# Will this change to a Trainium2 kernel pass its check?

The kernel runs 3 model parts in a row (unet, rnnt, qwen05) on the 8 cores of one Trainium2 chip. It is written with Tile and Bass and kept as a source tree under src/, which a build step joins into one file. The check builds it, runs it in the instruction-level simulator with the race detector on, and compares the outputs with a reference. The source before the change passes.

## The change

~~~diff
--- a/src/common/exchange.py
+++ b/src/common/exchange.py
@@ -1,12 +1,14 @@
+from src.common.order import behind
 from src.common.shapes import CORES
 ALL = [list(range(CORES))]
-def gather(k, dst, src, pattern, stream="main", **sizes):
-    _send(k, dst, src, stream, sizes, repeat=pattern)
+def gather(k, dst, src, pattern, stream="main", after=None, **sizes):
+    _send(k, dst, src, stream, sizes, after, repeat=pattern)
 def scatter(k, dst, src, pattern, stream="main", **sizes):
-    _send(k, dst, src, stream, sizes, rearrange=pattern)
-def _send(k, dst, src, stream, sizes, **word):
+    _send(k, dst, src, stream, sizes, None, rearrange=pattern)
+def _send(k, dst, src, stream, sizes, after, **word):
     with k.tc.collective(replica_groups=ALL, shared_outs=[dst], sems=1, stream=stream) as cc:
         (recv,) = cc.sems
         inc = cc.remote_dma_broadcast_einops(dst, src, remote_sem=recv, sizes=sizes or None, **word)
+        behind(k, cc.last_trigger.ins, after)
         cc.wait_inc(recv, inc, acquire=[dst])
 
--- a/src/common/output.py
+++ b/src/common/output.py
@@ -1,5 +1,4 @@
 from src.common.exchange import gather
-from src.common.order import queued
 from src.common.shapes import BF16, CORES, P, RUN
 class Rows:
     def __init__(self, k, n, part, own, ch):
@@ -11,12 +10,11 @@
         for t in range(tiles):
             k.nc.tensor.transpose(ps[:, t, :], y[:, t, :], k.consts.ident[:])
         k.nc.vector.tensor_copy(self.rows[:], ps[:].rearrange("p t c -> p (t c)"))
-    def send(self):
+    def send(self, after=None):
         self.every = self.k.nc.dram_tensor(self.name, [self.own // RUN, CORES, RUN, self.ch], BF16)
-        gather(self.k, self.every[:, :, :, :], self.rows[:], "R (i s) c -> S i R s c", stream="rows", s=RUN)
-    def store(self, engine, after=None):
+        gather(self.k, self.every[:, :, :, :], self.rows[:], "R (i s) c -> S i R s c", stream="rows", after=after, s=RUN)
+    def store(self, engine):
         first = self.own * CORES * int(self.part or 0)
         out = self.k.outs[self.n][first : first + self.own * CORES, :].rearrange("(i r s) c -> i r s c", r=CORES, s=RUN)
-        dma = engine.dma_start(out=out, in_=self.every[:, :, :, :])
-        queued(self.k, dma.ins, after)
+        engine.dma_start(out=out, in_=self.every[:, :, :, :])
 
--- a/src/qwen/attention.py
+++ b/src/qwen/attention.py
@@ -18,14 +18,14 @@
         self.mix, self.p, self.tot, self.pt = k.sb(f"q_mix{h}", [P, PER, OWN], BF16), {}, {}, {}
     def scores(self, i, g):
         k, nc, h, part = self.k, self.k.nc, self.h, slice(g * D, g * D + D)
-        w, ps = h * EACH + i, k.ps("qs_ps", [ROWS, WINDOWS, CORES, RUN], bank=4 + g)
+        w, ps = h * EACH + i, k.ps("qs_ps", [ROWS, WINDOWS, CORES, RUN], bank=4 - 2 * i + g)
         heads = self.q[part, i].rearrange("p m s -> p (m s)")
         for b in range(h + 1):
             n = EACH if b < h else i + 1
             nc.tensor.matmul(ps[:, b * EACH : b * EACH + n], lhsT=heads, rhs=self.keys[b][part, :n], start=b == 0, stop=False, skip_group_check=True)
         nc.tensor.matmul(ps[:, w], lhsT=self.spread, rhs=self.mask, start=False, stop=True, skip_group_check=True)
-        self.p[i, g] = k.sb(f"qp{g}", [ROWS, WINDOWS * P], BF16)
-        self.tot[i, g] = exponents(k, "qw", ps[:, : w + 1].rearrange("q i r s -> q (i r s)"), self.p[i, g][:, : (w + 1) * P], g)
+        self.p[i, g] = k.sb(f"qp{h}{i}{g}", [ROWS, WINDOWS * P], BF16)
+        self.tot[i, g] = exponents(k, "qw", ps[:, : w + 1].rearrange("q i r s -> q (i r s)"), self.p[i, g][:, : (w + 1) * P], f"{i}{g}")
     def turned(self, i, g):
         k = self.k
         k.nc.vector.reciprocal(out=self.tot[i, g][:], in_=self.tot[i, g][:])
@@ -46,11 +46,14 @@
         for i in range(EACH):
             for g in range(GROUPS):
                 self.scores(i, g)
-            yield
+        yield
+        for i in range(EACH):
             for g in range(GROUPS):
                 self.turned(i, g)
+            if i:
+                self.mixed(i - 1)
             yield
-            self.mixed(i)
+        self.mixed(EACH - 1)
         yield
 def add_attention(k, l, h, x, mix, name):
     nc, out = k.nc, k.sb(name, [P, TILES, OWN], F32)
--- a/src/qwen/feed.py
+++ b/src/qwen/feed.py
@@ -3,11 +3,11 @@
 from src.common.norm import over_rows, over_tiles
 from src.common.shapes import ACT, ALU, BF16, CORES, F32, P
 from src.qwen.config import OWN, TILES, TOKENS, UNIT_TILES
-from src.qwen.project import row_factor
+from src.qwen.project import row_factor, squares_summed
 def spread_rows(k, l, h, x, vec):
     nc, xg, out = k.nc, k.sb(f"q_xg{h}", [P, TILES, OWN], F32), k.sb(f"q_h{h}", [P, TILES, OWN], BF16)
     nc.gpsimd.tensor_tensor(out=xg[:], in0=x[:], in1=over_rows(vec["g_m", l], OWN), op=ALU.mult)
-    factor = row_factor(k, h, x, bank=5)
+    factor = row_factor(k, h, squares_summed(k, h, x, bank=5))
     nc.vector.tensor_tensor(out=out[:], in0=xg[:], in1=over_tiles(factor[:], TILES), op=ALU.mult)
     every = k.sb(f"h_all{h}", [P, CORES, TILES * OWN], BF16)
     gather(k, every[:], out[:].rearrange("p t n -> p (t n)"), "R p f -> S p R f", stream=f"rows_of_{h}")
@@ -26,7 +26,7 @@
         nc.vector.tensor_tensor(out=hid[:size, m, :], in0=gate[:size], in1=flat[:, 1], op=ALU.mult)
         if m == 0:
             k.stream.window(f"units{l}{h}", mm)
-        yield
+        yield mm
 def shares(k, l, h, hid):
     nc, w = k.nc, k.stream[f"qwen_down{l}"]
     part = k.sb(f"part{h}", [P, CORES, TILES * OWN], BF16)
--- a/src/qwen/layer.py
+++ b/src/qwen/layer.py
@@ -7,7 +7,7 @@
 from src.qwen.rows import first_rows, result
 class Qwen:
     def __init__(self, k, pid):
-        self.k, self.x, self.queries, self.every, self.sent, self.parts = k, [None] * HALVES, {}, {}, {}, {}
+        self.k, self.x, self.queries, self.every, self.sent, self.parts, self.first = k, [None] * HALVES, {}, {}, {}, {}, {}
         self.tables = load.Tables(k, pid)
         self.keys, self.values = ([[None] * HALVES for _ in range(LAYERS)] for _ in range(2))
     def prepare(self):
@@ -16,7 +16,9 @@
     def begin(self, h, y1):
         self.x[h] = first_rows(self.k, h, y1)
     def project(self, l, h):
-        self.queries[h], self.every[h] = project_half(self.k, l, h, self.x[h], self.vec, self.tables)
+        if l:
+            self.settle(h)
+        self.queries[h], self.every[h] = yield from project_half(self.k, l, h, self.x[h], self.vec, self.tables)
     def attend(self, l, h):
         k, q, every = self.k, self.queries[h], self.every[h]
         self.keys[l][h], self.values[l][h], first = every, *value_tiles(k, h, every)
@@ -27,9 +29,14 @@
         yield
         self.sent[h] = spread_rows(k, l, h, self.x[h], self.vec)
         yield
+    def side(self, l, h):
+        yield from self.project(l, h)
+        yield from self.attend(l, h)
     def feed(self, l, h):
         hid = self.k.sb(f"hid{h}", [P, len(UNIT_TILES), TOKENS], BF16)
-        yield from units(self.k, l, h, self.sent[h], hid)
+        for mm in units(self.k, l, h, self.sent[h], hid):
+            self.first.setdefault(f"units{l}{h}", mm)
+            yield
         self.parts[h] = yield from shares(self.k, l, h, hid)
     def settle(self, h):
         self.x[h] = add_shares(self.k, h, self.x[h], self.parts[h], f"q_xa{h}")
--- a/src/qwen/plan.py
+++ b/src/qwen/plan.py
@@ -6,11 +6,13 @@
     ITEMS += [(f"{name}{h}", size) for name, size in (
         ("q_xa", 896), ("q_xb", 896), ("q_xg", 896), ("q_sq", 448), ("q_v", 128), ("q_y", 128), ("q_t", 128), ("q_h", 448),
         ("kv_t", 256), ("kv_b", 128), ("k_cos", 128), ("k_sin", 128), ("kv_send", 128), ("kv_all", 1024), ("v_keys", 512),
-        ("q_q", 448), ("q_mix", 448), ("q_pair", 256), ("h_all", 3584), ("hid", 2560), ("qp", 1024), ("qpt", 896), ("qw_max", 32), ("qw_sum", 32), ("gate", 1024), ("rows1", 1280))]
+        ("q_q", 448), ("q_mix", 448), ("q_pair", 256), ("h_all", 3584), ("hid", 2560), ("qp", 1024), ("qpt", 896), ("qw_max0", 32), ("qw_sum0", 32), ("qw_max1", 32), ("qw_sum1", 32), ("gate", 1024), ("rows1", 1280))]
 ITEMS += [("q_f", 896), ("q_b", 448), ("q_cos", 896), ("q_sin", 896)]
 PLAN = lay(*SHARED, [(f"{name}{h}", 3584) for h in range(2) for name in ("part", "parts")]) | lay(*REST, ITEMS)
 for h in range(2):
     PLAN[f"q_out{h}"] = PLAN[f"q_h{h}"]
     PLAN[f"rows2{h}"] = PLAN[f"h_all{h}"]
     PLAN[f"v_flat{h}"] = PLAN[f"q_xg{h}"]
+    for g in range(2):
+        PLAN[f"qp{h}0{g}"], PLAN[f"qp{h}1{g}"] = PLAN[f"qp{g}"], PLAN[f"hid{h}"] + 1024 * g
 
--- a/src/qwen/project.py
+++ b/src/qwen/project.py
@@ -3,13 +3,14 @@
 from src.common.norm import column_sums, over_rows, over_tiles, rsqrt
 from src.common.shapes import ACT, ALU, BF16, CORES, D, F32, P
 from src.qwen.config import CH, EACH, EPS, OWN, PER, RUN, TILES
-def row_factor(k, h, x, bank):
-    nc, sq = k.nc, k.sb(f"q_sq{h}", [P, TILES, OWN], BF16)
-    nc.scalar.activation(out=sq[:], in_=x[:], func=ACT.Square)
-    tot = column_sums(k, "rms_ps", sq, bank)
+def squares_summed(k, h, x, bank):
+    sq = k.sb(f"q_sq{h}", [P, TILES, OWN], BF16)
+    k.nc.scalar.activation(out=sq[:], in_=x[:], func=ACT.Square)
+    return column_sums(k, "rms_ps", sq, bank)
+def row_factor(k, h, tot):
     v, y, t = (k.sb(f"{n}{h}", [P, OWN], F32) for n in ("q_v", "q_y", "q_t"))
-    nc.vector.tensor_scalar(out=v[:], in0=tot[:], scalar1=1.0 / CH, scalar2=EPS, op0=ALU.mult, op1=ALU.add)
-    rsqrt(nc, y[:], v[:], t[:])
+    k.nc.vector.tensor_scalar(out=v[:], in0=tot[:], scalar1=1.0 / CH, scalar2=EPS, op0=ALU.mult, op1=ALU.add)
+    rsqrt(k.nc, y[:], v[:], t[:])
     return y
 def rotate(k, names, x, trig, rot, ps, out, like):
     nc, n = k.nc, x.shape[1]
@@ -18,15 +19,12 @@
     nc.gpsimd.tensor_tensor(out=a[:], in0=x, in1=over_tiles(trig[:, 0], n), op=ALU.mult)
     nc.vector.tensor_tensor(out=b[:], in0=ps, in1=over_tiles(trig[:, 1], n), op=ALU.mult)
     nc.vector.tensor_tensor(out=out, in0=like(a[:]), in1=like(b[:]), op=ALU.add)
-def keys_values(k, l, h, xg, factor, vec, trig, rot):
+def keys_values(k, l, h, ps, factor, vec, trig, rot):
     nc = k.nc
-    ps = k.ps("kv_ps", [P, 2, OWN], bank=5)
-    for n, name in enumerate("kv"):
-        project(nc, ps[:, n, :], k.stream[f"qwen_{name}{l}"], 0, xg)
     t, b, send = k.sb(f"kv_t{h}", [P, 2, OWN], F32), k.sb(f"kv_b{h}", [P, 1, OWN], BF16), k.sb(f"kv_send{h}", [P, 2, OWN], BF16)
     nc.vector.tensor_tensor(out=t[:], in0=ps[:], in1=over_tiles(factor[:], 2), op=ALU.mult)
     nc.vector.tensor_scalar(out=b[:, 0, :], in0=t[:, 0, :], scalar1=vec["b_k", l], scalar2=None, op0=ALU.add)
-    nc.vector.tensor_scalar(out=send[:, 1, :], in0=t[:, 1, :], scalar1=vec["b_v", l], scalar2=None, op0=ALU.add)
+    nc.scalar.activation(out=send[:, 1, :], in_=t[:, 1, :], func=ACT.Identity, bias=vec["b_v", l], scale=1.0)
     rot_ps = k.ps("krot_ps", [P, 1, OWN], bank=6)
     rotate(k, (f"k_cos{h}", f"k_sin{h}"), b[:], trig[:, 0:2], rot, rot_ps[:], send[:, 0:1, :], lambda v: v)
     every = k.sb(f"kv_all{h}", [P, CORES, 2 * OWN], BF16)
@@ -38,12 +36,9 @@
         n = tiles.stop - tiles.start
         k.nc.vector.tensor_tensor(out=f[out, odd : 7 : 2, :], in0=ps[src, tiles, :], in1=over_tiles(factor[src, :], n), op=ALU.mult)
     return f
-def queries(k, l, h, xg, factor, vec, trig, rot):
-    nc, ps = k.nc, k.ps("q_ps", [P, TILES, OWN], bank=7)
-    for m in range(TILES):
-        project(nc, ps[:, m, :], k.stream[f"qwen_q{l}"], m, xg)
+def queries(k, l, h, ps, factor, vec, trig, rot):
     f, b, q = pair_heads(k, ps, factor), k.sb("q_b", [P, PER, OWN], BF16), k.sb(f"q_q{h}", [P, EACH, PER, RUN], BF16)
-    nc.vector.tensor_tensor(out=b[:], in0=f[:], in1=over_rows(vec["b_q", l], OWN), op=ALU.add)
+    k.nc.vector.tensor_tensor(out=b[:], in0=f[:], in1=over_rows(vec["b_q", l], OWN), op=ALU.add)
     rot_ps = k.ps("qrot_ps", [P, PER, OWN], bank=6)
     rotate(k, ("q_cos", "q_sin"), b[:], trig[:, 2:4], rot, rot_ps[:], q[:].rearrange("p i m s -> p m i s"),
            lambda v: v.rearrange("p m (i s) -> p m i s", i=EACH))
@@ -51,8 +46,18 @@
 def project_half(k, l, h, x, vec, tables):
     xg = k.sb(f"q_xg{h}", [P, TILES, OWN], BF16)
     k.nc.vector.tensor_tensor(out=xg[:], in0=x[:], in1=over_rows(vec["g_a", l], OWN), op=ALU.mult)
-    factor = row_factor(k, h, x, bank=7)
+    kv_ps, q_ps = k.ps("kv_ps", [P, 2, OWN], bank=5), k.ps("q_ps", [P, TILES, OWN], bank=7)
+    for n, name in enumerate("kv"):
+        project(k.nc, kv_ps[:, n, :], k.stream[f"qwen_{name}{l}"], 0, xg)
+    tot = squares_summed(k, h, x, bank=6)
+    for m in range(TILES):
+        project(k.nc, q_ps[:, m, :], k.stream[f"qwen_q{l}"], m, xg)
+    factor = row_factor(k, h, tot)
+    yield
     trig = tables.trig[:, :, h * OWN : (h + 1) * OWN]
-    every = keys_values(k, l, h, xg, factor, vec, trig, tables.rot)
-    return queries(k, l, h, xg, factor, vec, trig, tables.rot), every
+    every = keys_values(k, l, h, kv_ps, factor, vec, trig, tables.rot)
+    yield
+    q = queries(k, l, h, q_ps, factor, vec, trig, tables.rot)
+    yield
+    return q, every
 
--- a/src/schedule.py
+++ b/src/schedule.py
@@ -10,6 +10,7 @@
 from src.unet.load import loads as unet_loads
 from src.windows import WINDOWS
 A, B = 0, 1
+WOVEN = "sm sm sm smm sm sm sm sm s"
 def run(k):
     pid = k.nc.partition_id()
     k.stream = Stream(k, unet_loads(k.ins) + rnnt_loads(k.ins) + qwen_loads(k.ins), WINDOWS)
@@ -28,29 +29,22 @@
         rows0.send()
         through(rnnt.finish(A))
         qwen.begin(A, rnnt.y1[A])
-        qwen.project(0, A)
+        through(qwen.project(0, A))
         rnnt.steps(2, 4)
         weave(qwen.attend(0, A), rnnt.finish(B), "ms ms ms ms mmm")
         qwen.begin(B, rnnt.y1[B])
-        qwen.project(0, B)
         rows0.store(k.nc.sync)
-        weave(qwen.feed(0, A), qwen.attend(0, B), "mmm s m s m s m s m s")
+        weave(qwen.feed(0, A), qwen.side(0, B), WOVEN)
         for rows in rnnt.rows:
-            rows.send()
-        qwen.settle(A)
-        qwen.project(1, A)
-        weave(qwen.feed(0, B), qwen.attend(1, A), "mm s m s m s m s m s m s")
+            rows.send(after=qwen.first["units00"])
+        weave(qwen.feed(0, B), qwen.side(1, A), WOVEN)
         for rows in rnnt.rows:
             rows.store(k.nc.sync)
-        qwen.settle(B)
-        qwen.project(1, B)
-        weave(qwen.feed(1, A), qwen.attend(1, B), "mmm s m s m s m s m s")
+        weave(qwen.feed(1, A), qwen.side(1, B), WOVEN)
         qwen.settle(A)
         ends = [qwen.result(A)]
-        chain = qwen.feed(1, B)
-        next(chain)
-        ends[0].send()
-        through(chain)
+        through(qwen.feed(1, B))
+        ends[0].send(after=qwen.first["units11"])
         ends[0].store(k.nc.sync)
         qwen.settle(B)
         ends.append(qwen.result(B))
~~~

## Review

The change moves the projections into generators, renames the qp tiles, and moves PSUM banks. The first question is how src/schedule.py orders the feeds, the attention sides and the row sends before the change.

~~~text
$ cat -n src/schedule.py | sed -n '1,58p'
1	from src.common.consts import Consts
2	from src.common.order import by_hand
3	from src.common.stream import Stream
4	from src.common.weave import through, weave
5	from src.qwen.layer import Qwen
6	from src.qwen.load import loads as qwen_loads
7	from src.rnnt.layer import Rnnt
8	from src.rnnt.load import loads as rnnt_loads
9	from src.unet.layer import Unet
10	from src.unet.load import loads as unet_loads
11	from src.windows import WINDOWS
12	A, B = 0, 1
13	def run(k):
14	    pid = k.nc.partition_id()
15	    k.stream = Stream(k, unet_loads(k.ins) + rnnt_loads(k.ins) + qwen_loads(k.ins), WINDOWS)
16	    with by_hand(k):
17	        k.consts = Consts(k)
18	        unet, rnnt, qwen = Unet(k, pid), Rnnt(k, pid), Qwen(k, pid)
19	        unet.begin()
20	        unet.prepare()
21	        unet.first()
22	        rnnt.prepare()
23	        qwen.prepare()
24	        y0, rows0 = unet.run()
25	        rnnt.begin(y0)
26	        rnnt.steps(0, 2)
27	        rows0.turn(y0)
28	        rows0.send()
29	        through(rnnt.finish(A))
30	        qwen.begin(A, rnnt.y1[A])
31	        qwen.project(0, A)
32	        rnnt.steps(2, 4)
33	        weave(qwen.attend(0, A), rnnt.finish(B), "ms ms ms ms mmm")
34	        qwen.begin(B, rnnt.y1[B])
35	        qwen.project(0, B)
36	        rows0.store(k.nc.sync)
37	        weave(qwen.feed(0, A), qwen.attend(0, B), "mmm s m s m s m s m s")
38	        for rows in rnnt.rows:
39	            rows.send()
40	        qwen.settle(A)
41	        qwen.project(1, A)
42	        weave(qwen.feed(0, B), qwen.attend(1, A), "mm s m s m s m s m s m s")
43	        for rows in rnnt.rows:
44	            rows.store(k.nc.sync)
45	        qwen.settle(B)
46	        qwen.project(1, B)
47	        weave(qwen.feed(1, A), qwen.attend(1, B), "mmm s m s m s m s m s")
48	        qwen.settle(A)
49	        ends = [qwen.result(A)]
50	        chain = qwen.feed(1, B)
51	        next(chain)
52	        ends[0].send()
53	        through(chain)
54	        ends[0].store(k.nc.sync)
55	        qwen.settle(B)
56	        ends.append(qwen.result(B))
57	        ends[1].send()
58	        ends[1].store(k.nc.scalar)
~~~

The diff edits src/qwen/plan.py. The question here is at which sizes and in which order the qwen items are laid, so that the offsets of qp, hid and the softmax tiles can be worked out.

~~~text
$ cat -n src/qwen/plan.py | sed -n '1,15p'
1	from src.common.arena import ACTS, lay
2	SHARED = ACTS[0], ACTS[0] + 14976
3	REST = SHARED[1], ACTS[1]
4	ITEMS = []
5	for h in range(2):
6	    ITEMS += [(f"{name}{h}", size) for name, size in (
7	        ("q_xa", 896), ("q_xb", 896), ("q_xg", 896), ("q_sq", 448), ("q_v", 128), ("q_y", 128), ("q_t", 128), ("q_h", 448),
8	        ("kv_t", 256), ("kv_b", 128), ("k_cos", 128), ("k_sin", 128), ("kv_send", 128), ("kv_all", 1024), ("v_keys", 512),
9	        ("q_q", 448), ("q_mix", 448), ("q_pair", 256), ("h_all", 3584), ("hid", 2560), ("qp", 1024), ("qpt", 896), ("qw_max", 32), ("qw_sum", 32), ("gate", 1024), ("rows1", 1280))]
10	ITEMS += [("q_f", 896), ("q_b", 448), ("q_cos", 896), ("q_sin", 896)]
11	PLAN = lay(*SHARED, [(f"{name}{h}", 3584) for h in range(2) for name in ("part", "parts")]) | lay(*REST, ITEMS)
12	for h in range(2):
13	    PLAN[f"q_out{h}"] = PLAN[f"q_h{h}"]
14	    PLAN[f"rows2{h}"] = PLAN[f"h_all{h}"]
15	    PLAN[f"v_flat{h}"] = PLAN[f"q_xg{h}"]
~~~

plan.py line 1 imports lay from src/common/arena.py. The question here is how a name is given its address.

~~~text
$ cat -n src/common/arena.py | sed -n '1,23p'
1	from src.common.shapes import F32, P, nbytes
2	RING = 0, 154368
3	KEEP = 154368, 158528
4	ACTS = 158528, 212480
5	BANK = 2048
6	def lay(start, end, items):
7	    out, at = {}, start
8	    for name, size in items:
9	        out[name], at = at, at + (size + 31) // 32 * 32
10	    assert at <= end, f"plan needs {at - end} bytes more"
11	    return out
12	class Arena:
13	    def __init__(self, sbuf, psum, plan):
14	        self.sbuf, self.psum, self.plan = sbuf, psum, plan
15	    def sb(self, name, shape, dtype=F32, at=None):
16	        at = self.plan[name] if at is None else at
17	        return self.sbuf.tile(list(shape), dtype, name=name, tag=name, offset=at)
18	    def ps(self, name, shape, bank, dtype=F32):
19	        cols = 1
20	        for n in shape[1:]:
21	            cols *= n
22	        assert shape[0] <= P and bank * BANK + cols * nbytes(dtype) <= 8 * BANK, name
23	        return self.psum.tile(list(shape), dtype, name=name, tag=f"{name}{bank}", offset=bank * BANK)
~~~

The diff imports behind from src/common/order.py, and schedule.py line 2 takes by_hand from it. The question here is what the helpers named behind and queued do with an instruction and its predecessor, and what they do when the predecessor is None.

~~~text
$ cat -n src/common/order.py | sed -n '1,17p'
1	from contextlib import contextmanager
2	from concourse import mybir
3	SYNC = mybir.DependencyInfo(mybir.DependencyClass.Sync, mybir.DependencyReason.DATA)
4	QUEUE = mybir.DependencyInfo(mybir.DependencyClass.NoSync, mybir.DependencyReason.SCHED_ONLY)
5	def behind(k, ins, other):
6	    if other is not None:
7	        k.tc.add_manual_dep(ins, other.ins.name, SYNC, reason="held back")
8	def queued(k, ins, other):
9	    if other is not None and not k.by_hand:
10	        k.tc.add_manual_dep(ins, other.ins.name, QUEUE, reason="queued")
11	@contextmanager
12	def by_hand(k):
13	    e = mybir.EngineType
14	    with k.tc.manual_schedule(engines={e.PE, e.Activation, e.DVE, e.SP}):
15	        k.by_hand = True
16	        yield
17	        k.by_hand = False
~~~

The diff edits src/qwen/attention.py. The question here is which tiles and banks the scores, turned and mixed stages use, and in which order.

~~~text
$ cat -n src/qwen/attention.py | sed -n '1,61p'
1	from src.common.matmul import accumulate, project
2	from src.common.shapes import ALU, BF16, CORES, D, F32, P
3	from src.common.softmax import divided, exponents, turn
4	from src.qwen.config import EACH, GROUPS, OWN, PER, ROWS, RUN, TILES, WINDOWS
5	def value_tiles(k, h, every):
6	    nc, ps = k.nc, k.ps("vt_ps", [P, EACH, P], bank=6, dtype=BF16)
7	    flat, out = k.sb(f"v_flat{h}", [P, EACH, CORES, RUN], BF16), k.sb(f"v_keys{h}", [P, EACH, P], BF16)
8	    first = nc.gpsimd.tensor_copy(flat[:], every[:, :, 1, :].rearrange("p r (i s) -> p i r s", i=EACH))
9	    for i in range(EACH):
10	        nc.tensor.transpose(ps[:, i, :], flat[:, i].rearrange("p r s -> p (r s)"), k.consts.ident[:])
11	    nc.vector.tensor_copy(out[:], ps[:])
12	    return out, first
13	class Attention:
14	    def __init__(self, k, h, q, keys, values, tables):
15	        self.k, self.h, self.q, self.values = k, h, q, values
16	        self.keys = [every[:, :, 0, :].rearrange("p r (i s) -> p i r s", s=RUN) for every in keys]
17	        self.spread, self.mask = tables.spread[:].rearrange("s m t -> s (m t)"), tables.mask[:].rearrange("s (r t) -> s r t", r=CORES)
18	        self.mix, self.p, self.tot, self.pt = k.sb(f"q_mix{h}", [P, PER, OWN], BF16), {}, {}, {}
19	    def scores(self, i, g):
20	        k, nc, h, part = self.k, self.k.nc, self.h, slice(g * D, g * D + D)
21	        w, ps = h * EACH + i, k.ps("qs_ps", [ROWS, WINDOWS, CORES, RUN], bank=4 + g)
22	        heads = self.q[part, i].rearrange("p m s -> p (m s)")
23	        for b in range(h + 1):
24	            n = EACH if b < h else i + 1
25	            nc.tensor.matmul(ps[:, b * EACH : b * EACH + n], lhsT=heads, rhs=self.keys[b][part, :n], start=b == 0, stop=False, skip_group_check=True)
26	        nc.tensor.matmul(ps[:, w], lhsT=self.spread, rhs=self.mask, start=False, stop=True, skip_group_check=True)
27	        self.p[i, g] = k.sb(f"qp{g}", [ROWS, WINDOWS * P], BF16)
28	        self.tot[i, g] = exponents(k, "qw", ps[:, : w + 1].rearrange("q i r s -> q (i r s)"), self.p[i, g][:, : (w + 1) * P], g)
29	    def turned(self, i, g):
30	        k = self.k
31	        k.nc.vector.reciprocal(out=self.tot[i, g][:], in_=self.tot[i, g][:])
32	        self.pt[i, g] = k.sb(f"qpt{g}", [P, WINDOWS, ROWS], BF16)
33	        turn(k, self.p.pop((i, g)), self.h * EACH + i + 1, k.ps("qpt_ps", [P, WINDOWS, ROWS], bank=6, dtype=BF16), self.pt[i, g],
34	             k.nc.vector.tensor_copy if g else k.nc.scalar.copy)
35	    def mixed(self, i):
36	        k, w = self.k, self.h * EACH + i
37	        ps, pair = k.ps("qmix_ps", [ROWS, GROUPS, D], bank=7), k.sb(f"q_pair{self.h}", [ROWS, GROUPS, D], BF16)
38	        for g in range(GROUPS):
39	            accumulate(k.nc, ps[:, g, :], ((self.pt[i, g][:, j, :], self.values[j // EACH][:, j % EACH, g * D : g * D + D]) for j in range(w + 1)))
40	        for g in range(GROUPS):
41	            divided(k, pair[:, g, :], ps[:, g, :], self.tot[i, g][:])
42	        back = k.ps("qback_ps", [P, ROWS], bank=7, dtype=BF16)
43	        k.nc.tensor.transpose(back[:], pair[:].rearrange("q g d -> q (g d)"), k.consts.ident[:ROWS, :ROWS])
44	        self.last = k.nc.scalar.copy(self.mix[:, :, i * RUN : (i + 1) * RUN], back[:].rearrange("p (m s) -> p m s", m=PER))
45	    def run(self):
46	        for i in range(EACH):
47	            for g in range(GROUPS):
48	                self.scores(i, g)
49	            yield
50	            for g in range(GROUPS):
51	                self.turned(i, g)
52	            yield
53	            self.mixed(i)
54	        yield
55	def add_attention(k, l, h, x, mix, name):
56	    nc, out = k.nc, k.sb(name, [P, TILES, OWN], F32)
57	    ps = k.ps("qo_ps", [P, TILES, OWN], bank=4)
58	    for m in range(TILES):
59	        project(nc, ps[:, m, :], k.stream[f"qwen_o{l}"], m, mix)
60	    nc.vector.tensor_tensor(out=out[:], in0=ps[:], in1=x[:], op=ALU.add)
61	    return out
~~~

Attention.scores used banks 4 and 5 per group, and the change gives i=1 banks 2 and 3; arena.py gives explicit offsets and plan.py sizes. Hazards to settle: PSUM banks shared with the feed, qp bytes in hid, softmax tiles, engine order, gather order. Which banks and tiles does the feed hold?

~~~text
$ cat -n src/qwen/feed.py | sed -n '1,52p'
1	from src.common.exchange import gather, scatter
2	from src.common.matmul import accumulate
3	from src.common.norm import over_rows, over_tiles
4	from src.common.shapes import ACT, ALU, BF16, CORES, F32, P
5	from src.qwen.config import OWN, TILES, TOKENS, UNIT_TILES
6	from src.qwen.project import row_factor
7	def spread_rows(k, l, h, x, vec):
8	    nc, xg, out = k.nc, k.sb(f"q_xg{h}", [P, TILES, OWN], F32), k.sb(f"q_h{h}", [P, TILES, OWN], BF16)
9	    nc.gpsimd.tensor_tensor(out=xg[:], in0=x[:], in1=over_rows(vec["g_m", l], OWN), op=ALU.mult)
10	    factor = row_factor(k, h, x, bank=5)
11	    nc.vector.tensor_tensor(out=out[:], in0=xg[:], in1=over_tiles(factor[:], TILES), op=ALU.mult)
12	    every = k.sb(f"h_all{h}", [P, CORES, TILES * OWN], BF16)
13	    gather(k, every[:], out[:].rearrange("p t n -> p (t n)"), "R p f -> S p R f", stream=f"rows_of_{h}")
14	    return every
15	def units(k, l, h, every, hid):
16	    nc, rows = k.nc, every[:].rearrange("p r (t n) -> p t r n", t=TILES)
17	    for m, size in enumerate(UNIT_TILES):
18	        ps = k.ps("unit_ps", [P, 2, CORES, OWN], bank=m % 2)
19	        for n, name in enumerate(("gate", "up")):
20	            w = k.stream[f"qwen_{name}{l}"]
21	            mm = accumulate(nc, ps[:size, n], ((w[:, t, m * P : m * P + size], rows[:, t]) for t in range(TILES)))
22	        gate = k.sb(f"gate{m % 2}", [P, TOKENS], F32)
23	        flat = ps[:size].rearrange("p n r t -> p n (r t)")
24	        nc.scalar.activation(out=gate[:size], in_=flat[:, 0], func=ACT.Tanh, scale=0.5)
25	        nc.vector.scalar_tensor_tensor(out=gate[:size], in0=gate[:size], scalar=1.0, in1=flat[:, 0], op0=ALU.add, op1=ALU.mult)
26	        nc.vector.tensor_tensor(out=hid[:size, m, :], in0=gate[:size], in1=flat[:, 1], op=ALU.mult)
27	        if m == 0:
28	            k.stream.window(f"units{l}{h}", mm)
29	        yield
30	def shares(k, l, h, hid):
31	    nc, w = k.nc, k.stream[f"qwen_down{l}"]
32	    part = k.sb(f"part{h}", [P, CORES, TILES * OWN], BF16)
33	    by_tile = part[:].rearrange("p r (t n) -> p t r n", t=TILES)
34	    for a in range(0, TILES, 2):
35	        b = min(a + 2, TILES)
36	        ps = k.ps("wd_ps", [P, 2, CORES, OWN], bank=2 + a // 2 % 2)
37	        for m in range(a, b):
38	            accumulate(nc, ps[:, m - a], ((w[:size, t, m * P : (m + 1) * P], hid[:size, t].rearrange("p (r n) -> p r n", r=CORES))
39	                                          for t, size in enumerate(UNIT_TILES)))
40	        (nc.scalar.copy if a // 2 % 2 else nc.vector.tensor_copy)(by_tile[:, a:b], ps[:, : b - a])
41	        if b < TILES:
42	            yield
43	    parts = k.sb(f"parts{h}", [P, CORES, TILES * OWN], BF16)
44	    scatter(k, parts[:], part[:], "R p S f -> S p R f", stream=f"parts{h}")
45	    yield
46	    return parts
47	def add_shares(k, h, x, parts, name):
48	    nc, tot = k.nc, k.ps("tot_ps", [P, TILES * OWN], bank=6)
49	    accumulate(nc, tot[:], ((k.consts.half[:], parts[:, r, :]) for r in range(CORES)))
50	    out = k.sb(name, [P, TILES, OWN], F32)
51	    nc.vector.tensor_tensor(out=out[:], in0=tot[:].rearrange("p (t n) -> p t n", t=TILES), in1=x[:], op=ALU.add)
52	    return out
~~~

The feed holds unit_ps in banks 0 and 1 and wd_ps in 2 and 3 (lines 18 and 36), and spread_rows takes bank 5, tot_ps bank 6. So scores at i=1 meet wd_ps. In which order does weave step the two chains under WOVEN?

~~~text
$ cat -n src/common/weave.py | sed -n '1,10p'
1	def weave(main, side, pattern):
2	    chains = {"m": main, "s": side}
3	    for name in pattern.replace(" ", ""):
4	        next(chains[name], None)
5	    for chain in (main, side):
6	        for _ in chain:
7	            pass
8	def through(chain):
9	    for _ in chain:
10	        pass
~~~

weave steps one chain per letter and then drains both (lines 3 to 7); an ended chain is skipped. The order of project and attend inside the side chain is next: at which yields does layer.py stop, and what is read by feed, attend and settle?

~~~text
$ cat -n src/qwen/layer.py | sed -n '1,37p'
1	from src.qwen import load
2	from src.qwen.attention import Attention, add_attention, value_tiles
3	from src.common.shapes import BF16, P
4	from src.qwen.config import HALVES, LAYERS, TOKENS, UNIT_TILES
5	from src.qwen.feed import add_shares, shares, spread_rows, units
6	from src.qwen.project import project_half
7	from src.qwen.rows import first_rows, result
8	class Qwen:
9	    def __init__(self, k, pid):
10	        self.k, self.x, self.queries, self.every, self.sent, self.parts = k, [None] * HALVES, {}, {}, {}, {}
11	        self.tables = load.Tables(k, pid)
12	        self.keys, self.values = ([[None] * HALVES for _ in range(LAYERS)] for _ in range(2))
13	    def prepare(self):
14	        self.tables.prepare(self.k)
15	        self.vec = self.tables.vec
16	    def begin(self, h, y1):
17	        self.x[h] = first_rows(self.k, h, y1)
18	    def project(self, l, h):
19	        self.queries[h], self.every[h] = project_half(self.k, l, h, self.x[h], self.vec, self.tables)
20	    def attend(self, l, h):
21	        k, q, every = self.k, self.queries[h], self.every[h]
22	        self.keys[l][h], self.values[l][h], first = every, *value_tiles(k, h, every)
23	        k.stream.window(f"keys{l}{h}", first)
24	        attention = Attention(k, h, q, self.keys[l][: h + 1], self.values[l][: h + 1], self.tables)
25	        yield from attention.run()
26	        self.x[h] = add_attention(k, l, h, self.x[h], attention.mix, f"q_xb{h}")
27	        yield
28	        self.sent[h] = spread_rows(k, l, h, self.x[h], self.vec)
29	        yield
30	    def feed(self, l, h):
31	        hid = self.k.sb(f"hid{h}", [P, len(UNIT_TILES), TOKENS], BF16)
32	        yield from units(self.k, l, h, self.sent[h], hid)
33	        self.parts[h] = yield from shares(self.k, l, h, hid)
34	    def settle(self, h):
35	        self.x[h] = add_shares(self.k, h, self.x[h], self.parts[h], f"q_xa{h}")
36	    def result(self, h):
37	        return result(self.k, h, self.x[h])
~~~

The layer shows nine side steps under the change: projection, keys_values, queries, all scores, two turned, mixed, add_attention, spread_rows. attention.py line 3 imports exponents and turn from src/common/softmax.py. The question here is which tiles exponents and turn allocate under the given suffix, and which engine reads the scores from PSUM.

~~~text
$ cat -n src/common/softmax.py | sed -n '1,14p'
1	from src.common.shapes import ACT, ALU, AX, F32
2	def exponents(k, name, scores, p, slot):
3	    nc, rows = k.nc, scores.shape[0]
4	    low, tot = (k.sb(f"{name}_{n}{slot}", [rows, 1], F32) for n in ("max", "sum"))
5	    nc.vector.tensor_reduce(out=low[:], in_=scores, axis=AX.X, op=ALU.max, negate=True)
6	    nc.scalar.activation(out=p, in_=scores, func=ACT.Exp, bias=low[:], scale=1.0, accum_out=tot[:])
7	    return tot
8	def turn(k, p, blocks, ps, out, copy):
9	    rows = p.shape[0]
10	    for b in range(blocks):
11	        k.nc.tensor.transpose(ps[:, b, :], p[:, b * 128 : b * 128 + 128], k.consts.ident[:rows, :rows])
12	    copy(out[:, :blocks, :], ps[:, :blocks, :])
13	def divided(k, out, mixed, tot):
14	    k.nc.vector.tensor_scalar(out=out, in0=mixed, scalar1=tot, scalar2=None, op0=ALU.mult)
~~~

Another hazard: attention.py line 32 names qpt by g, and the new run fills it for i=1 before mixed(0). The question here is where in src/ qpt, its PSUM tile, the dict pt and the pools occur, and whether any placement separates i=0 from i=1.

~~~text
$ grep -rnE 'qpt|\.pt\[|bufs|tile_pool|sbuf_pool|psum_pool|Identity' src
src/qwen/plan.py:9:        ("q_q", 448), ("q_mix", 448), ("q_pair", 256), ("h_all", 3584), ("hid", 2560), ("qp", 1024), ("qpt", 896), ("qw_max", 32), ("qw_sum", 32), ("gate", 1024), ("rows1", 1280))]
src/qwen/attention.py:32:        self.pt[i, g] = k.sb(f"qpt{g}", [P, WINDOWS, ROWS], BF16)
src/qwen/attention.py:33:        turn(k, self.p.pop((i, g)), self.h * EACH + i + 1, k.ps("qpt_ps", [P, WINDOWS, ROWS], bank=6, dtype=BF16), self.pt[i, g],
src/qwen/attention.py:39:            accumulate(k.nc, ps[:, g, :], ((self.pt[i, g][:, j, :], self.values[j // EACH][:, j % EACH, g * D : g * D + D]) for j in range(w + 1)))
src/main.py:17:    with tc.sbuf_pool(name="arena", bufs=1) as sbuf, tc.psum_pool(name="banks", bufs=1) as psum:
src/unet/attention.py:21:        self.pt[h] = k.sb(f"pt{h % 2}", [P, RUNS, OWN], BF16)
src/unet/attention.py:22:        turn(k, self.p.pop(h), RUNS, k.ps("pt_ps", [P, RUNS, OWN], bank=4 + h % 2, dtype=BF16), self.pt[h],
src/unet/attention.py:27:        first = accumulate(k.nc, ps[:], ((self.pt[h][:, i, :], self.v_all[:, i, h * D : h * D + D]) for i in range(RUNS)))
src/unet/attention.py:36:            k.nc.scalar.activation(out=self.mix[:, j, :], in_=ps[:], func=ACT.Identity, bias=self.vec["b_v"][:, j : j + 1], scale=1.0)
src/unet/qkv.py:16:            nc.scalar.activation(out=h[:, j, :], in_=x2[:, j, :], func=ACT.Identity, scale=a[:, j : j + 1], bias=b[:, j : j + 1])
src/unet/qkv.py:24:        k.nc.scalar.activation(out=k_own[:, m, :], in_=ps[:], func=ACT.Identity, bias=vec["b_k"][:, m : m + 1], scale=1.0)
src/unet/resnet.py:52:        nc.scalar.activation(out=out[:, :, 1:17], in_=ps[:, :, 1:17], func=ACT.Identity, bias=bias[:, m : m + 1], accum_out=sums[:, 0, m : m + 1])
src/unet/resnet.py:55:        nc.scalar.activation(out=out[:, :, 0:18:17], in_=ps[:, :, 0:18:17], func=ACT.Identity, bias=bias[:, m : m + 1])
~~~

The grep over src/ for qpt shows the one placement per g (plan.py line 9, attention.py line 32), and bufs=1 for each pool (main.py line 17). The question here is what the docs say of manual_schedule, which order.py line 14 opens: the order that the listed engines keep and what happens when that order contradicts a wait.

~~~text
$ grep -rnE 'manual_schedule|Deadlock detected' docs/trainium-docs/programming-models
(library or docs, not printed)
~~~

The grep over the docs pointed to 02-tile.md lines 62 and 206. What do lines 44 to 66 say of a tile read after its successor's allocation?

~~~text
$ cat -n docs/trainium-docs/programming-models/02-tile.md | sed -n '44,68p'
(library or docs, not printed)
~~~

02-tile.md line 48 says of tiles placed by offset that they may overlap, and that the first write of one is held until every tile written before it on the same bytes has been used for the last time. Line 184 says that inside a manual_schedule region the listed engines issue in written order, and line 206 that the compile stops if an instruction there needs a pool slot which only a later instruction of its own engine frees. The question is whether the check confirms a cycle through qpt0, qpt_ps and PE.

## Verdict

1. The change runs turned(1, g) for both groups before mixed(0). Before, mixed(0) preceded turned(1, g).
2. attention.py line 32 places pt[i, g] in qpt{g}, and plan.py line 9 gives one place per g. main.py line 17 gives bufs=1. The change splits qp and the softmax tiles by i, but not qpt.
3. Tile makes the first write of the new qpt0 wait for the last use of the old one. That use is mixed(0), line 39, on PE.
4. order.py line 14 keeps PE and Activation in written order. PE has the transposes of turned(1, 0), those of turned(1, 1), then mixed(0).
5. The transposes of turned(1, 1) need qpt_ps, bank 6, which the scalar copy of turned(1, 0) must first read (softmax.py line 12, attention.py line 34). That copy waits for mixed(0), which stands behind those transposes on PE: a cycle. It arises in attend(0, A) already.
6. qp in hid: feed(l, h) allocates hid{h} after attend(l, h), so these lines show no clash. The plan sums to 38976 bytes, exactly the room in REST.
7. Banks 2 and 3: scores are read within their step, before wd_ps in shares.
8. Gather edges point to matmuls written earlier. The qpt cycle weighs most.

Forecast: deadlock.

## The check

~~~text
tile_stack_unet_rnnt_qwen05.py: 42 modules, 1212 lines
E   concourse.bass_interp.DeadlockException: Deadlock detected!
E   Tile kv_all0_3147 (needed by I-3148, InstRemoteDMABroadcastHostgenTriggerAnt from src/common/exchange.py:9) is waiting for a slot of tag 'kv_all0' (without tag= or offset=, a tile's tag is its name) of pool 'arena' (bufs=1); all of that tag's slots are held by kv_all0_1883.
E   Tile parts0_2970 (needed by I-2972, InstRemoteDMABroadcastHostgenTriggerAnt from src/common/exchange.py:9) is waiting for a slot of tag 'parts0' (without tag= or offset=, a tile's tag is its name) of pool 'arena' (bufs=1); live tiles on the bytes of that tag's free slots: r_x1_2223.
E   Tile qpt_ps_2280 (needed by I-2281, InstMatmult from src/common/softmax.py:11) is waiting for a slot of tag 'qpt_ps6' of pool 'banks' (bufs=1); all of that tag's slots are held by qpt_ps_2274.
E   Tile qpt0_2273 (needed by I-2277, InstTensorCopy from src/common/softmax.py:12) is waiting for a slot of tag 'qpt0' (without tag= or offset=, a tile's tag is its name) of pool 'arena' (bufs=1); all of that tag's slots are held by qpt0_2253.
E   If the tiles on a line above must be live at the same time, raise bufs= for their tag or give some of them another tag.
E   If tiles on the same bytes must be live at the same time, give one of them other bytes, for example with offset= or a larger ring window.
Core 0 deadlocked waiting for tile slot kv_all0_3147 (space=SB, bytes=131072, tag=Some("kv_all0_arena_95")) in I-3148
Core 0 deadlocked waiting for tile slot parts0_2970 (space=SB, bytes=458752, tag=Some("parts0_arena_95")) in I-2972
Core 0 deadlocked waiting for tile slot qpt_ps_2280 (space=PSUM, bytes=262144, tag=Some("qpt_ps6_banks_98")) in I-2281
Core 0 deadlocked waiting for tile slot qpt0_2273 (space=SB, bytes=114688, tag=Some("qpt0_arena_95")) in I-2277
(cores stuck: [0]; every core's waits and its program are in check.log)
1 failed
~~~

## Finding the cause

The check printed two waits of the predicted cycle: qpt0_2273 waits on qpt0_2253, and qpt_ps_2280 on qpt_ps_2274. The plan has no room left in REST, so bytes dead after the queries step are wanted. Where in src/ are q_cos, q_sin and q_f named?

~~~text
$ grep -rnE 'q_cos|q_sin|q_f\b|"q_b"|qpt' src
src/qwen/project.py:34:    f, lo, hi = k.sb("q_f", [P, PER, OWN], F32), slice(0, D), slice(D, P)
src/qwen/project.py:40:    f, b, q = pair_heads(k, ps, factor), k.sb("q_b", [P, PER, OWN], BF16), k.sb(f"q_q{h}", [P, EACH, PER, RUN], BF16)
src/qwen/project.py:43:    rotate(k, ("q_cos", "q_sin"), b[:], trig[:, 2:4], rot, rot_ps[:], q[:].rearrange("p i m s -> p m i s"),
src/qwen/plan.py:9:        ("q_q", 448), ("q_mix", 448), ("q_pair", 256), ("h_all", 3584), ("hid", 2560), ("qp", 1024), ("qpt", 896), ("qw_max0", 32), ("qw_sum0", 32), ("qw_max1", 32), ("qw_sum1", 32), ("gate", 1024), ("rows1", 1280))]
src/qwen/plan.py:10:ITEMS += [("q_f", 896), ("q_b", 448), ("q_cos", 896), ("q_sin", 896)]
src/qwen/attention.py:32:        self.pt[i, g] = k.sb(f"qpt{g}", [P, WINDOWS, ROWS], BF16)
src/qwen/attention.py:33:        turn(k, self.p.pop((i, g)), self.h * EACH + i + 1, k.ps("qpt_ps", [P, WINDOWS, ROWS], bank=6, dtype=BF16), self.pt[i, g],
~~~

The rotation tiles are allocated in src/qwen/project.py. The question here is whether any of them is still read after the queries step ends, so that the transposed probabilities of i=1 may lie there.

~~~text
$ cat -n src/qwen/project.py | sed -n '1,63p'
1	from src.common.exchange import gather
2	from src.common.matmul import project
3	from src.common.norm import column_sums, over_rows, over_tiles, rsqrt
4	from src.common.shapes import ACT, ALU, BF16, CORES, D, F32, P
5	from src.qwen.config import CH, EACH, EPS, OWN, PER, RUN, TILES
6	def squares_summed(k, h, x, bank):
7	    sq = k.sb(f"q_sq{h}", [P, TILES, OWN], BF16)
8	    k.nc.scalar.activation(out=sq[:], in_=x[:], func=ACT.Square)
9	    return column_sums(k, "rms_ps", sq, bank)
10	def row_factor(k, h, tot):
11	    v, y, t = (k.sb(f"{n}{h}", [P, OWN], F32) for n in ("q_v", "q_y", "q_t"))
12	    k.nc.vector.tensor_scalar(out=v[:], in0=tot[:], scalar1=1.0 / CH, scalar2=EPS, op0=ALU.mult, op1=ALU.add)
13	    rsqrt(k.nc, y[:], v[:], t[:])
14	    return y
15	def rotate(k, names, x, trig, rot, ps, out, like):
16	    nc, n = k.nc, x.shape[1]
17	    a, b = (k.sb(name, [P, n, OWN], F32) for name in names)
18	    nc.tensor.matmul(ps, lhsT=rot, rhs=x, start=True, stop=True)
19	    nc.gpsimd.tensor_tensor(out=a[:], in0=x, in1=over_tiles(trig[:, 0], n), op=ALU.mult)
20	    nc.vector.tensor_tensor(out=b[:], in0=ps, in1=over_tiles(trig[:, 1], n), op=ALU.mult)
21	    nc.vector.tensor_tensor(out=out, in0=like(a[:]), in1=like(b[:]), op=ALU.add)
22	def keys_values(k, l, h, ps, factor, vec, trig, rot):
23	    nc = k.nc
24	    t, b, send = k.sb(f"kv_t{h}", [P, 2, OWN], F32), k.sb(f"kv_b{h}", [P, 1, OWN], BF16), k.sb(f"kv_send{h}", [P, 2, OWN], BF16)
25	    nc.vector.tensor_tensor(out=t[:], in0=ps[:], in1=over_tiles(factor[:], 2), op=ALU.mult)
26	    nc.vector.tensor_scalar(out=b[:, 0, :], in0=t[:, 0, :], scalar1=vec["b_k", l], scalar2=None, op0=ALU.add)
27	    nc.scalar.activation(out=send[:, 1, :], in_=t[:, 1, :], func=ACT.Identity, bias=vec["b_v", l], scale=1.0)
28	    rot_ps = k.ps("krot_ps", [P, 1, OWN], bank=6)
29	    rotate(k, (f"k_cos{h}", f"k_sin{h}"), b[:], trig[:, 0:2], rot, rot_ps[:], send[:, 0:1, :], lambda v: v)
30	    every = k.sb(f"kv_all{h}", [P, CORES, 2 * OWN], BF16)
31	    gather(k, every[:], send[:].rearrange("p n t -> p (n t)"), "R p f -> S p R f", stream=f"kv{h}")
32	    return every[:].rearrange("p r (n t) -> p r n t", n=2)
33	def pair_heads(k, ps, factor):
34	    f, lo, hi = k.sb("q_f", [P, PER, OWN], F32), slice(0, D), slice(D, P)
35	    for out, odd, src, tiles in ((lo, 0, lo, slice(0, 4)), (lo, 1, hi, slice(0, 3)), (hi, 0, hi, slice(3, 7)), (hi, 1, lo, slice(4, 7))):
36	        n = tiles.stop - tiles.start
37	        k.nc.vector.tensor_tensor(out=f[out, odd : 7 : 2, :], in0=ps[src, tiles, :], in1=over_tiles(factor[src, :], n), op=ALU.mult)
38	    return f
39	def queries(k, l, h, ps, factor, vec, trig, rot):
40	    f, b, q = pair_heads(k, ps, factor), k.sb("q_b", [P, PER, OWN], BF16), k.sb(f"q_q{h}", [P, EACH, PER, RUN], BF16)
41	    k.nc.vector.tensor_tensor(out=b[:], in0=f[:], in1=over_rows(vec["b_q", l], OWN), op=ALU.add)
42	    rot_ps = k.ps("qrot_ps", [P, PER, OWN], bank=6)
43	    rotate(k, ("q_cos", "q_sin"), b[:], trig[:, 2:4], rot, rot_ps[:], q[:].rearrange("p i m s -> p m i s"),
44	           lambda v: v.rearrange("p m (i s) -> p m i s", i=EACH))
45	    return q
46	def project_half(k, l, h, x, vec, tables):
47	    xg = k.sb(f"q_xg{h}", [P, TILES, OWN], BF16)
48	    k.nc.vector.tensor_tensor(out=xg[:], in0=x[:], in1=over_rows(vec["g_a", l], OWN), op=ALU.mult)
49	    kv_ps, q_ps = k.ps("kv_ps", [P, 2, OWN], bank=5), k.ps("q_ps", [P, TILES, OWN], bank=7)
50	    for n, name in enumerate("kv"):
51	        project(k.nc, kv_ps[:, n, :], k.stream[f"qwen_{name}{l}"], 0, xg)
52	    tot = squares_summed(k, h, x, bank=6)
53	    for m in range(TILES):
54	        project(k.nc, q_ps[:, m, :], k.stream[f"qwen_q{l}"], m, xg)
55	    factor = row_factor(k, h, tot)
56	    yield
57	    trig = tables.trig[:, :, h * OWN : (h + 1) * OWN]
58	    every = keys_values(k, l, h, kv_ps, factor, vec, trig, tables.rot)
59	    yield
60	    q = queries(k, l, h, q_ps, factor, vec, trig, tables.rot)
61	    yield
62	    return q, every
~~~

src/unet/plan.py was not printed before the check. The question here is whether the unet plan lays tiles over the qwen plan's bytes in REST, and from which offset it starts.

~~~text
$ cat -n src/unet/plan.py | sed -n '1,11p'
1	from src.common.arena import lay
2	from src.qwen.plan import REST, SHARED
3	from src.rnnt.plan import FIRST
4	EARLY = [("x_rows", 1280), ("h1", 1200), ("y1", 2160), ("h2", 1080), ("member", 1280), ("gn_sq", 384), ("xT", 1200)]
5	LATE = [
6	    ("groups", 3840), ("gn_sums", 64), ("gn_own", 64), ("gn_all", 512), ("gn_tot", 64), ("gn_a", 32), ("gn_b", 32), ("gn_t", 32), ("cbias", 32),
7	    ("x2", 1920), ("h3", 960), ("k_own", 960), ("v_own", 1280), ("q_own", 960), ("k_all", 7680), ("v_all", 7680),
8	    ("p0", 1536), ("p1", 1536), ("p2", 1536), ("pt0", 1152), ("pt1", 1152), ("u_max0", 32), ("u_sum0", 32), ("u_max1", 32), ("u_sum1", 32), ("u_max2", 32), ("u_sum2", 32), ("mix", 960), ("pair0", 256), ("pair1", 256), ("rows0", 1280),
9	]
10	PLAN = lay(SHARED[0] + sum(size for _, size in FIRST), SHARED[1], EARLY) | lay(*REST, LATE)
11	PLAN["mask_f"], PLAN["trig_rows"] = PLAN["mix"], PLAN["q_own"]
~~~

The lines read show q_cos and q_sin written and read in rotate alone (project.py lines 43 and 19 to 21), before the scores step of the same half; the unet plan's layout over REST is for the earlier section. The question is whether qpt for i=1 placed there ends the cycle.

The message names qpt0_2273, needed by a copy in softmax.py line 12 and waiting for a slot held by qpt0_2253, and qpt_ps_2280, needed by a transpose in line 11 and held by qpt_ps_2274. The change moved mixed(0) behind turned(1, g) in Attention.run, while attention.py line 32 still names the transposed probabilities by g. The copy of turned(1, 0) waits for mixed(0) to read the old qpt0. PE issues the transposes of turned(1, 1) before mixed(0), and these need bank 6, which that unissued copy must read first. So PE and the copy wait on each other. The printed kv_all0 and parts0 waits likely follow from this stop, since the projections and the shares stand later in the schedule.

~~~diff
--- a/src/qwen/attention.py
+++ b/src/qwen/attention.py
@@ -29,7 +29,7 @@
     def turned(self, i, g):
         k = self.k
         k.nc.vector.reciprocal(out=self.tot[i, g][:], in_=self.tot[i, g][:])
-        self.pt[i, g] = k.sb(f"qpt{g}", [P, WINDOWS, ROWS], BF16)
+        self.pt[i, g] = k.sb(f"qpt{i}{g}", [P, WINDOWS, ROWS], BF16)
         turn(k, self.p.pop((i, g)), self.h * EACH + i + 1, k.ps("qpt_ps", [P, WINDOWS, ROWS], bank=6, dtype=BF16), self.pt[i, g],
              k.nc.vector.tensor_copy if g else k.nc.scalar.copy)
     def mixed(self, i):
--- a/src/qwen/plan.py
+++ b/src/qwen/plan.py
@@ -13,6 +13,7 @@
     PLAN[f"q_out{h}"] = PLAN[f"q_h{h}"]
     PLAN[f"rows2{h}"] = PLAN[f"h_all{h}"]
     PLAN[f"v_flat{h}"] = PLAN[f"q_xg{h}"]
+    PLAN[f"qpt0{h}"], PLAN[f"qpt1{h}"] = PLAN[f"qpt{h}"], PLAN[("q_cos", "q_sin")[h]]
     for g in range(2):
         PLAN[f"qp{h}0{g}"], PLAN[f"qp{h}1{g}"] = PLAN[f"qp{g}"], PLAN[f"hid{h}"] + 1024 * g
 
~~~

The build likely no longer stops at qpt0 or qpt_ps, because the copies of turned(1, g) write bytes whose last readers stand earlier, in rotate. The kernel likely passes the check with mixed(0) still behind turned(1, g); a second fault of the change, hidden by this stop, stays possible.

~~~text
tile_stack_unet_rnnt_qwen05.py: 42 modules, 1213 lines
Relative error of output 0 in the simulator: 2.865e-03
Relative error of output 1 in the simulator: 3.731e-03
Relative error of output 2 in the simulator: 4.201e-03
1 passed
~~~

The fix was run again with one part left out at a time (lines of the changed kernel):
- src/qwen/attention.py:32: needed; without it: E   concourse.bass_interp.DeadlockException: Deadlock detected!
- src/qwen/plan.py:16: needed; without it: E   KeyError: 'qpt00'

## Why

The change makes Attention.run in src/qwen/attention.py write turned(1, g) before mixed(0), while line 32 still places both values of i in qpt{g}, with bufs=1. The scalar copy of turned(1, 0) into the new qpt0 waits for mixed(0) to read the old one. PE, listed in the manual_schedule region of src/common/order.py, has the transposes of turned(1, 1) written before mixed(0), and they need bank 6, which that copy must read first: a cycle. The build's deadlock names both waits, qpt0_2273 and qpt_ps_2280; PE's part follows from the code. With qpt{i}{g} on separate bytes the check passed; without the edit of line 32 a deadlock came back.

In these runs, one qpt place per group held with mixed(0) written before turned(1, g) and failed with it after; separate places for each i held with mixed(0) after.

Read before the verdict: src/schedule.py:1-58, src/qwen/plan.py:1-15, src/common/arena.py:1-23, src/common/order.py:1-17, src/qwen/attention.py:1-61, src/qwen/feed.py:1-52, src/common/weave.py:1-10, src/qwen/layer.py:1-37, src/common/softmax.py:1-14, docs/trainium-docs/programming-models/02-tile.md:44-68.
